# Will this change to a Trainium2 kernel pass its check?

The kernel runs 3 model parts in a row (amd135, samvit, qwen05) on the 8 cores of one Trainium2 chip. It is written with Tile and Bass and kept as a source tree under src/, which a build step joins into one file. The check builds it, runs it in the instruction-level simulator with the race detector on, and compares the outputs with a reference. The source before the change passes.

## The change

~~~diff
--- a/src/amd135/attend.py
+++ b/src/amd135/attend.py
@@ -1,7 +1,6 @@
 from src.amd135 import columns, gather, scores
 from src.amd135.config import GROUPS, ORDER, WINDOWS
 from src.common import out, pe, softmax
-from src.common.kinds import ACT
 BEHIND = {(0, 0): [7], (0, 1): [8], (0, 2): [9], (0, 3): [10, 11], (1, 0): [12], (1, 1): [13], (1, 2): [14]}
 def unit(k, r, i):
     kind, j = ORDER[i]
@@ -39,5 +38,4 @@
     for g in range(GROUPS):
         for w in range(WINDOWS):
             softmax.weights(k, 12 * r + 4 * g + w, 128 - 32 * w, 32 if w == 1 else 0)
-    k.act.preload_act_table(ACT.Silu)
 
--- a/src/amd135/config.py
+++ b/src/amd135/config.py
@@ -1,6 +1,5 @@
 LAYERS = 2
 LOADS = 7
-EPS = 1e-6
 PAIRS = 6
 GROUPS = 3
 WINDOWS = 4
--- a/src/amd135/mlp.py
+++ b/src/amd135/mlp.py
@@ -1,5 +1,6 @@
 from src.amd135.plan import down, gate, up
 from src.common.kinds import ACT, ALU
+from src.common.norm import EXP_LOG
 from src.common.pe import flips, wide
 from src.common.stream import row
 UNITS = 4
@@ -50,6 +51,7 @@
         last.then_inc(s.dn, 1)
 def act(k, r):
     t, s, a = k.t, k.s, k.act
+    a.preload_act_table(ACT.Silu)
     a.wait_ge(s.rs, 2 * r + 2)
     a.wait_ge(s.hk, 8)
     for j in range(UNITS + 1):
@@ -65,7 +67,7 @@
             a.wait_ge(s.th, 4 * r + j)
             dst = t.hidT[:, 4 * j - 4 : 4 * j].rearrange("p c n -> p (c n)")
             a.copy(dst, t.bank16(6 + (j - 1) % 2)[:, 0:512]).then_inc(s.hT2, 1)
-    a.preload_act_table(ACT.Exp)
+    a.preload_act_table_set(EXP_LOG)
 def dve(k, r):
     t, s, v = k.t, k.s, k.dve
     for j in range(UNITS):
--- a/src/common/consts.py
+++ b/src/common/consts.py
@@ -1,6 +1,6 @@
 import numpy as np
 from concourse import bass
-from src.common.kinds import ALU, BF, CORES, F32, NEG, P
+from src.common.kinds import ALU, CORES, EPS, NEG, P
 GAINS = [
     ("samvit_g_a", 24, 6), ("samvit_b_a", 30, 6), ("samvit_g_m", 36, 6), ("samvit_b_m", 42, 6),
 ]
@@ -41,7 +41,7 @@
     v.tensor_copy(t.eye[:], t.tabA[:].rearrange("p (n f) -> p n f", n=3))
     v.tensor_copy(t.vecs[:, 0:24], t.gains[:, 0:24])
     v.tensor_copy(t.x[:], t.xb[:])
-    nc.gpsimd.memset(t.stat[:, 15:16], -0.5)
+    nc.gpsimd.memset(t.stat[:, 3:4], EPS)
     keys = t.tabB[:].rearrange("p (r j i) -> p r j i", r=CORES, j=4)
     nc.gpsimd.iota(keys, [[16, CORES], [128, 4], [1, 16]], base=0, channel_multiplier=0, allow_small_or_imprecise_dtypes=True)
     nc.gpsimd.memset(t.vA[:], 1.0)
--- a/src/common/kinds.py
+++ b/src/common/kinds.py
@@ -6,5 +6,6 @@
 X = mybir.AxisListType.X
 P = 128
 CORES = 8
+EPS = 1e-6
 NEG = -(2.0**100)
 
--- a/src/common/norm.py
+++ b/src/common/norm.py
@@ -1,23 +1,24 @@
 from src.common.kinds import ACT, ALU
 from src.common.pe import flips, warm
-def rms(k, n, gains, eps):
+EXP_LOG = "natural_log_exp_and_others"
+def rms(k, n, gains):
     t, s = k.t, k.s
     k.act.wait_ge(s.xb, n)
     if n and n % 2 == 0:
         k.act.wait_ge(s.lpx, 8 * n)
     k.act.activation(t.ra[:], t.xb[:], ACT.Square, scale=768.0**-0.5, accum_out=t.stat[:, 0:1]).then_inc(s.ss, 1)
+    k.act.wait_ge(s.ss, n + 1)
+    root(k, n, t.stat[:, 0:1], t.stat[:, 1:2]).then_inc(s.rs, 1)
     turn(k, n, n)
     for half in range(2):
         k.dve.wait_ge(s.tp, 2 * n + half + 1)
         src = t.bank16(6 + half)[:, 0:384].rearrange("p (c n) -> p c n", c=3)
         k.dve.tensor_tensor(t.hT[:, 3 * half : 3 * half + 3], src, gains(3 * half, 3 * half + 3), ALU.mult).then_inc(s.ht, 1)
-    root(k, n, eps)
-def root(k, n, eps):
-    t, s = k.t, k.s
-    k.pool.wait_ge(s.ss, n + 1)
-    k.pool.tensor_scalar(t.stat[:, 2:3], t.stat[:, 0:1], eps, None, ALU.add).then_inc(s.st3, 1)
-    k.pool.wait_ge(s.st3, n + 1)
-    k.pool.tensor_tensor(t.stat[:, 1:2], t.stat[:, 2:3], t.stat[:, 15:16], ALU.pow).then_inc(s.rs, 1)
+def root(k, n, mean, over, scale=1.0):
+    t, s, a = k.t, k.s, k.act
+    a.activation(over, mean, ACT.Ln, bias=t.stat[:, 3:4], scale=scale).then_inc(s.st3, 1)
+    a.wait_ge(s.st3, n + 1)
+    return a.activation(over, over, ACT.Exp, scale=-0.5)
 def turn(k, n, ready):
     t, s = k.t, k.s
     if n:
@@ -27,7 +28,7 @@
         flips(k.pe, t.bank16(6 + half), t.xb, 3 * half, 3, t.eye[:, 0], 6).then_inc(s.tp, 1)
     if n:
         warm(k, 3, 2)
-def layer(k, n, i, need, rows, gain, bias, eps):
+def layer(k, n, i, need, rows, gain, bias):
     t, s, v = k.t, k.s, k.dve
     v.wait_ge(*need)
     st = t.lnst
@@ -36,10 +37,8 @@
     last.then_inc(s.bn, 1)
     v.wait_ge(s.bn, 2 * i + 1)
     v.bn_aggr(st[:, 12:14], st[:, 0:12]).then_inc(s.bn, 1)
-    k.pool.wait_ge(s.bn, 2 * i + 2)
-    k.pool.tensor_scalar(st[:, 14:15], st[:, 13:14], eps, None, ALU.add).then_inc(s.st3, 1)
-    k.pool.wait_ge(s.st3, n + 1)
-    k.pool.tensor_tensor(st[:, 15:16], st[:, 14:15], t.stat[:, 15:16], ALU.pow).then_inc(s.rs, 1)
+    k.act.wait_ge(s.bn, 2 * i + 2)
+    root(k, n, st[:, 13:14], st[:, 15:16]).then_inc(s.rs, 1)
     v.wait_ge(s.rs, n + 1)
     v.tensor_scalar(t.xb[:], rows[:], st[:, 12:13], st[:, 15:16], ALU.subtract, ALU.mult).then_inc(s.xb, 1)
     turn(k, n, n + 1)
--- a/src/qwen05/config.py
+++ b/src/qwen05/config.py
@@ -1,4 +1,3 @@
-EPS = 1e-6
 WIDTH, CHUNKS = 896, 7
 FIRST_LOAD = 21
 HIDDEN = 608
--- a/src/qwen05/finish.py
+++ b/src/qwen05/finish.py
@@ -4,6 +4,7 @@
     k.pool.memset(k.t.yq[:], 0.0).then_inc(k.s.qg, 1)
 def emit(k):
     t, s, v = k.t, k.s, k.dve
+    v.wait_ge(s.qg, 1)
     v.wait_ge(s.y2a, 64)
     for n, done in ((4, 29), (2, 30), (1, 31)):
         v.tensor_tensor(t.yq[:, 0:n], t.yq[:, 0:n], t.yq[:, n : 2 * n], ALU.add).then_inc(s.qd, 1)
--- a/src/qwen05/mix.py
+++ b/src/qwen05/mix.py
@@ -6,7 +6,7 @@
 def products(k):
     t, s, pe = k.t, k.s, k.pe
     n = FIRST_LOAD + 6
-    pe.wait_ge(s.qa, 2)
+    pe.wait_ge(s.qa, 3)
     pe.wait_ge(s.ld[n % 10], 32 * (n // 10 + 1))
     w = t.qw[:].rearrange("p a (k j g) -> p a k j g", k=4, j=8)
     for bk in range(4):
--- a/src/qwen05/mlp.py
+++ b/src/qwen05/mlp.py
@@ -17,11 +17,12 @@
     last.then_inc(s.qp, 1)
 def gates(k):
     t, s = k.t, k.s
+    k.act.preload_act_table(ACT.Silu)
     k.act.wait_ge(s.qp, 14)
     for rows, cols in ((128, slice(0, 64)), (96, slice(64, 80))):
         last = k.act.activation(t.sq[0:rows, cols], t.bank(4)[0:rows, cols], ACT.Silu)
     last.then_inc(s.qa, 1)
-    k.dve.wait_ge(s.qa, 3)
+    k.dve.wait_ge(s.qa, 5)
     for rows, cols in ((128, slice(0, 64)), (96, slice(64, 80))):
         last = k.dve.tensor_tensor(t.hq[0:rows, cols], t.bank(5)[0:rows, cols], t.sq[0:rows, cols], ALU.mult)
     last.then_inc(s.qd, 1)
--- a/src/qwen05/norm.py
+++ b/src/qwen05/norm.py
@@ -1,6 +1,7 @@
 from src.common.kinds import ALU, X
-from src.qwen05.config import CHUNKS, EPS, WIDTH
-def emit(k, x, gains, out, pe, dve, pool):
+from src.common.norm import root
+from src.qwen05.config import CHUNKS, WIDTH
+def emit(k, x, gains, out, pe, dve, act, n):
     t, s, v = k.t, k.s, k.dve
     g = t.vecs[:, gains : gains + CHUNKS].unsqueeze(2).broadcast_to([128, CHUNKS, 2])
     v.wait_ge(s.qd, dve)
@@ -11,11 +12,9 @@
     k.pe.matmul(sums, t.ones32[:], t.qs[:].rearrange("p c b -> p (c b)"), start=True, stop=True).then_inc(s.qp, 1)
     v.wait_ge(s.qp, pe + 1)
     v.tensor_reduce(t.qm[:, 0:2], sums.rearrange("p (c b) -> p b c", b=2), X, ALU.add).then_inc(s.qd, 1)
-    k.pool.wait_ge(s.qd, dve + 3)
-    k.pool.tensor_scalar(t.qm[:, 2:4], t.qm[:, 0:2], 1.0 / WIDTH, EPS, ALU.mult, ALU.add).then_inc(s.qg, 1)
-    k.pool.wait_ge(s.qg, pool + 1)
-    k.pool.tensor_tensor(t.qm[:, 4:6], t.qm[:, 2:4], t.stat[:, 15:16].broadcast_to([128, 2]), ALU.pow).then_inc(s.qg, 1)
-    v.wait_ge(s.qg, pool + 2)
+    k.act.wait_ge(s.qd, dve + 3)
+    root(k, n, t.qm[:, 0:2], t.qm[:, 4:6], 1.0 / WIDTH).then_inc(s.qa, 1)
+    v.wait_ge(s.qa, act + 1)
     r = t.qm[:, 4:6].unsqueeze(1).broadcast_to([128, CHUNKS, 2])
     v.tensor_tensor(out, t.qa[:], r, ALU.mult).then_inc(s.qd, 1)
 
--- a/src/qwen05/out.py
+++ b/src/qwen05/out.py
@@ -21,6 +21,7 @@
     k.pe.transpose(t.bank16(1)[0:14, 0:128], flat(t.ph), t.eye[:, 0]).then_inc(s.qp, 1)
     k.dve.wait_ge(s.qp, 12)
     k.dve.tensor_copy(t.pt[0:14], t.bank16(1)[0:14, 0:128]).then_inc(s.qd, 1)
+    k.pool.wait_ge(s.qg, 1)
     k.pool.wait_ge(s.qd, 25)
     exchange.gather(k, t.pgt[0:14], t.pt[0:14], s.pga, s.lpg)
     exchange.gather(k, t.pgx[:], flat(t.px), s.pgb, s.lpg)
--- a/src/qwen05/scores.py
+++ b/src/qwen05/scores.py
@@ -53,5 +53,4 @@
     k.act.wait_ge(s.qp, 7)
     k.act.activation(t.qw[:], both[:, :, 0:N], ACT.Exp, scale=0.125).then_inc(s.qa, 1)
     k.act.activation(t.qwn[0:2], both[0:2, :, N : N + 14], ACT.Exp, scale=0.125).then_inc(s.qa, 1)
-    k.act.preload_act_table(ACT.Silu)
 
--- a/src/samvit/attend.py
+++ b/src/samvit/attend.py
@@ -1,5 +1,4 @@
 from src.common import out, pe, softmax
-from src.common.kinds import ACT
 from src.common.pe import add
 from src.samvit.config import AT, FIRST_COLUMNS, FIRST_UNIT, ORDER, ROUND
 HALVES = (slice(0, 64), slice(64, 128))
@@ -85,5 +84,4 @@
     softmax.mixed(k, 3 * ROUND + 2, 2, FIRST_COLUMNS + 3)
     for g in range(3):
         softmax.weights(k, FIRST_COLUMNS + g, 128)
-    k.act.preload_act_table(ACT.Gelu_apprx_tanh)
 
--- a/src/samvit/config.py
+++ b/src/samvit/config.py
@@ -1,4 +1,3 @@
-EPS = 1e-6
 ROUND = 2
 LOADS, FIRST_LOAD = 7, 14
 GROUPS = 3
--- a/src/samvit/mlp.py
+++ b/src/samvit/mlp.py
@@ -1,4 +1,5 @@
 from src.common.kinds import ACT
+from src.common.norm import EXP_LOG
 from src.common.pe import flips, wide
 from src.common.stream import row
 from src.samvit.config import B_DOWN, B_UP, GU0, HID0, NORM
@@ -53,12 +54,13 @@
         last.then_inc(s.dn, 1)
 def act(k):
     t, s, a = k.t, k.s, k.act
+    a.preload_act_table(ACT.Gelu_apprx_tanh)
     for j in range(UNITS):
         a.wait_ge(s.gu, GU0 + j + 1)
         if j >= 2:
             a.wait_ge(s.th, HID0 + j - 1)
         a.activation(t.hid[:, j % 2], t.pair(j % 2)[:, 0:768], ACT.Gelu_apprx_tanh).then_inc(s.hid, 1)
-    a.preload_act_table(ACT.Exp)
+    a.preload_act_table_set(EXP_LOG)
 def dve(k):
     t, s, v = k.t, k.s, k.dve
     for j in range(UNITS):
--- a/src/schedule.py
+++ b/src/schedule.py
@@ -1,6 +1,6 @@
 from src import feed
 from src.amd135 import attend, finish, gather, mlp, plan, qkv
-from src.amd135.config import EPS, LAYERS
+from src.amd135.config import LAYERS
 from src.common import consts, halves, norm, out, pe
 from src.common.kinds import BF, CORES, P
 from src.qwen05 import begin, cache
@@ -39,7 +39,7 @@
         for r in range(LAYERS):
             if r == 0:
                 pe.warm(k, 5, 18)
-            norm.rms(k, 2 * r, consts.gain(k, 6 * r), EPS)
+            norm.rms(k, 2 * r, consts.gain(k, 6 * r))
             if r == 0:
                 consts.build_turns(k)
             qkv.products(k, r)
@@ -58,7 +58,7 @@
             out.product(k, r, 1, weight)
             out.residual(k, r, 2 * r + 1)
             gather.release(k, r)
-            norm.rms(k, 2 * r + 1, consts.gain(k, 12 + 6 * r), EPS)
+            norm.rms(k, 2 * r + 1, consts.gain(k, 12 + 6 * r))
             halves.swap_rows(k, r, True)
             if r == 1:
                 consts.build_later(k)
@@ -76,7 +76,7 @@
     with k.tc.tile_critical(done=k.ended(tensors, (s.ep, s.ea, s.ev, s.eg, s.es))):
         feed.late(k)
         k.pe.wait_ge(s.xb, 4)
-        norm.layer(k, sam_config.NORM, 0, (s.xa, 16), k.t.xs, sam_config.G_A, sam_config.B_A, sam_config.EPS)
+        norm.layer(k, sam_config.NORM, 0, (s.xa, 16), k.t.xs, sam_config.G_A, sam_config.B_A)
         sam_finish.begin(k)
         sam_qkv.products(k)
         sam_qkv.leave(k)
@@ -90,7 +90,7 @@
         out.turned(k, sam_config.ROUND, 1)
         out.product(k, sam_config.ROUND, 1, weight)
         out.residual(k, sam_config.ROUND)
-        norm.layer(k, sam_config.NORM + 1, 1, (s.x, sam_config.X0 + 1), k.t.x, sam_config.G_M, sam_config.B_M, sam_config.EPS)
+        norm.layer(k, sam_config.NORM + 1, 1, (s.x, sam_config.X0 + 1), k.t.x, sam_config.G_M, sam_config.B_M)
         halves.swap_rows(k, sam_config.ROUND, False)
         sam_mlp.emit(k)
         halves.send_part(k, sam_config.ROUND)
@@ -105,7 +105,7 @@
     tensors = k.used(QWEN05)
     with k.tc.tile_critical(done=k.ended(tensors, (s.ep, s.ea, s.ev, s.eg, s.es))):
         begin.emit(k)
-        q_norm.emit(k, t.qx[:], q_config.G_A, t.qh[:], 1, 1, 0)
+        q_norm.emit(k, t.qx[:], q_config.G_A, t.qh[:], 1, 1, 0, 6)
         q_finish.clear(k)
         q_qkv.products(k)
         q_qkv.turns(k)
@@ -115,7 +115,7 @@
         q_mix.products(k)
         q_mix.leave(k)
         q_out.product(k)
-        q_norm.emit(k, t.px[:], q_config.G_M, t.ph[:], 10, 20, 3)
+        q_norm.emit(k, t.px[:], q_config.G_M, t.ph[:], 10, 20, 3, 7)
         q_out.gather(k)
         q_mlp.products(k)
         q_mlp.gates(k)
@@ -126,7 +126,7 @@
         for arm in k.pool.switch_core_id(n=128):
             if arm.logical % 8 == 0:
                 k.pool.wait_ge(s.lhq, 8)
-        k.close((s.qp, 16), (s.qa, 3), (s.qd, 33))
+        k.close((s.qp, 16), (s.qa, 5), (s.qd, 33))
 def run(k):
     nc = k.nc
     k.y1_all = nc.dram_tensor("y1_all", [P, CORES, 768], BF)
~~~

## Review

The diff moves the qwen05 root from the pool engine to the act engine, so qg loses increments and qa gains two. This grep asks for the lines of src/ that use s.qg, s.qa, s.st3 or s.rs, an indexed stat, t.qa or yq.

~~~text
$ grep -rnE 's\.(qg|qa|st3|rs)\b|stat\[|t\.qa\b|"(qg|qa|st3|rs)"|yq' src
src/qwen05/mix.py:9:    pe.wait_ge(s.qa, 2)
src/qwen05/norm.py:8:    v.tensor_tensor(t.qa[:], x, g, ALU.mult).then_inc(s.qd, 1)
src/qwen05/norm.py:15:    k.pool.tensor_scalar(t.qm[:, 2:4], t.qm[:, 0:2], 1.0 / WIDTH, EPS, ALU.mult, ALU.add).then_inc(s.qg, 1)
src/qwen05/norm.py:16:    k.pool.wait_ge(s.qg, pool + 1)
src/qwen05/norm.py:17:    k.pool.tensor_tensor(t.qm[:, 4:6], t.qm[:, 2:4], t.stat[:, 15:16].broadcast_to([128, 2]), ALU.pow).then_inc(s.qg, 1)
src/qwen05/norm.py:18:    v.wait_ge(s.qg, pool + 2)
src/qwen05/norm.py:20:    v.tensor_tensor(out, t.qa[:], r, ALU.mult).then_inc(s.qd, 1)
src/qwen05/mlp.py:23:    last.then_inc(s.qa, 1)
src/qwen05/mlp.py:24:    k.dve.wait_ge(s.qa, 3)
src/qwen05/mlp.py:41:    sends.to_rank0(k, lambda r: t.yq[:, r], t.yp[:], s.y2a, s.ly2, 8)
src/qwen05/finish.py:4:    k.pool.memset(k.t.yq[:], 0.0).then_inc(k.s.qg, 1)
src/qwen05/finish.py:9:        v.tensor_tensor(t.yq[:, 0:n], t.yq[:, 0:n], t.yq[:, n : 2 * n], ALU.add).then_inc(s.qd, 1)
src/qwen05/finish.py:13:    y = t.yq[:, 0].rearrange("p (c r b) -> p c r b", c=CHUNKS, b=2)
src/qwen05/scores.py:54:    k.act.activation(t.qw[:], both[:, :, 0:N], ACT.Exp, scale=0.125).then_inc(s.qa, 1)
src/qwen05/scores.py:55:    k.act.activation(t.qwn[0:2], both[0:2, :, N : N + 14], ACT.Exp, scale=0.125).then_inc(s.qa, 1)
src/schedule.py:25:QWEN05 = """ring eye vecs turn ones ones32 mnew stat kpos xq pgh pgx yq qx qa qs qm qh qk qc qg qn vt ma mb mc nm d28 qw qwn rq qo mx
src/schedule.py:129:        k.close((s.qp, 16), (s.qa, 3), (s.qd, 33))
src/common/norm.py:8:    k.act.activation(t.ra[:], t.xb[:], ACT.Square, scale=768.0**-0.5, accum_out=t.stat[:, 0:1]).then_inc(s.ss, 1)
src/common/norm.py:18:    k.pool.tensor_scalar(t.stat[:, 2:3], t.stat[:, 0:1], eps, None, ALU.add).then_inc(s.st3, 1)
src/common/norm.py:19:    k.pool.wait_ge(s.st3, n + 1)
src/common/norm.py:20:    k.pool.tensor_tensor(t.stat[:, 1:2], t.stat[:, 2:3], t.stat[:, 15:16], ALU.pow).then_inc(s.rs, 1)
src/common/norm.py:40:    k.pool.tensor_scalar(st[:, 14:15], st[:, 13:14], eps, None, ALU.add).then_inc(s.st3, 1)
src/common/norm.py:41:    k.pool.wait_ge(s.st3, n + 1)
src/common/norm.py:42:    k.pool.tensor_tensor(st[:, 15:16], st[:, 14:15], t.stat[:, 15:16], ALU.pow).then_inc(s.rs, 1)
src/common/norm.py:43:    v.wait_ge(s.rs, n + 1)
src/common/halves.py:8:        k.pool.wait_ge(s.rs, 2 * i + 2)
src/common/halves.py:9:        jobs.append((t.rB[:], t.stat[:, 1:2], s.rx, 16))
src/common/arena.py:61:    ("yq", [8, 112], F32, "@kt"),
src/common/arena.py:63:    ("qa", [7, 2], F32, "@pT+64"),
src/common/arena.py:69:    ("qg", [14, 2], BF, "@pT+512"),
src/common/consts.py:44:    nc.gpsimd.memset(t.stat[:, 15:16], -0.5)
src/amd135/mlp.py:53:    a.wait_ge(s.rs, 2 * r + 2)
src/amd135/mlp.py:62:            over = (t.stat[:, 1:2], t.rB[:])[j // 2]
src/amd135/mlp.py:76:        up_, over = t.bank(2 * (j % 2) + 1), (t.stat[:, 1:2], t.rB[:])[j // 2]
src/amd135/qkv.py:57:    v.wait_ge(s.rs, 2 * r + 1)
src/amd135/qkv.py:58:    v.tensor_scalar(t.csr[:], t.cs[:], t.stat[:, 1:2], None, ALU.mult).then_inc(s.cs, 1)
src/amd135/qkv.py:73:    a.wait_ge(s.rs, 2 * r + 1)
src/amd135/qkv.py:83:    a.activation(t.vA[:, :, 0:64], src, ACT.Copy, scale=t.stat[:, 1:2]).then_inc(s.va, 1)
~~~

The grep showed the semaphore qg used only in qwen05/norm.py and qwen05/finish.py, with yq placed at "@kt" in arena.py:61 and stat listed in schedule.py:25. The qwen05 memset of yq loses the norm wait on qd ahead of it on pool. What encloses and orders the critical sections in schedule.py?

~~~text
$ cat -n src/schedule.py | sed -n '10,89p'
10	from src.qwen05 import mlp as q_mlp
11	from src.qwen05 import norm as q_norm
12	from src.qwen05 import out as q_out
13	from src.qwen05 import qkv as q_qkv
14	from src.qwen05 import scores as q_scores
15	from src.samvit import attend as sam_attend
16	from src.samvit import config as sam_config
17	from src.samvit import finish as sam_finish
18	from src.samvit import mlp as sam_mlp
19	from src.samvit import plan as sam_plan
20	from src.samvit import qkv as sam_qkv
21	from src.samvit import swap
22	AMD135 = """knock ring kg vg kt eye mask maskw vecs cs csr x xb hT ra rb kr qr kT vA qT mE mL mT pT rs4 mix mixT sg hid hidT stat
23	xs brow hank turn mnew tabT vrow gains hank32 cs2 tq tabB kn hB rB pr po"""
24	SAMVIT = "knock ring eye vecs brow hank x xb hT kT vA qT mE mT pT rs4 mix mixT hid hidT stat lnst xs kp vp kn kpos xq hB pr po"
25	QWEN05 = """ring eye vecs turn ones ones32 mnew stat kpos xq pgh pgx yq qx qa qs qm qh qk qc qg qn vt ma mb mc nm d28 qw qwn rq qo mx
26	ph px pt pgt sq hq yp yb yo"""
27	def first_meeting(k):
28	    t, nc = k.t, k.nc
29	    nc.gpsimd.memset(t.knock[:], 0.0)
30	    with k.tc.collective(replica_groups=[list(range(CORES))], shared_outs=[t.knocks[:]], sems=1) as cc:
31	        inc = cc.remote_dma_broadcast_einops(t.knocks[:], t.knock[:], remote_sem=cc.sems[0], repeat="R p f -> S p R f")
32	        cc.wait_inc(cc.sems[0], inc, acquire=[t.knocks[:]], block_collective=True)
33	def amd135(k):
34	    s = k.s
35	    shared = [d[:, :, :] for d in (*k.keys_all[0].values(), *k.keys_all[1].values(), *k.values_all[0], *k.values_all[1])]
36	    tensors = k.used(AMD135) + shared
37	    with k.tc.tile_critical(done=k.ended(tensors, (s.ep, s.ea, s.ev, s.eg, s.es))):
38	        feed.early(k)
39	        for r in range(LAYERS):
40	            if r == 0:
41	                pe.warm(k, 5, 18)
42	            norm.rms(k, 2 * r, consts.gain(k, 6 * r), EPS)
43	            if r == 0:
44	                consts.build_turns(k)
45	            qkv.products(k, r)
46	            qkv.turns(k, r)
47	            qkv.leave(k, r)
48	            if r == 0:
49	                consts.build_masks(k)
50	            gather.keys_and_values(k, r)
51	            if r == 0:
52	                consts.spread_bias(k)
53	            attend.emit(k, r)
54	            weight = lambda c, r=r: plan.narrow(r, plan.WO + c)
55	            out.product(k, r, 0, weight)
56	            out.turn(k, r, 1)
57	            out.turned(k, r, 1)
58	            out.product(k, r, 1, weight)
59	            out.residual(k, r, 2 * r + 1)
60	            gather.release(k, r)
61	            norm.rms(k, 2 * r + 1, consts.gain(k, 12 + 6 * r), EPS)
62	            halves.swap_rows(k, r, True)
63	            if r == 1:
64	                consts.build_later(k)
65	            mlp.emit(k, r)
66	            halves.send_part(k, r)
67	            halves.residual(k, r, 2 * r + 2, r < LAYERS - 1)
68	        finish.hand_over(k, 2 * LAYERS)
69	        for sem, n in ((s.lk, 48 * LAYERS), (s.lv, 64 * LAYERS), (s.crl, 16 * LAYERS)):
70	            k.pool.wait_ge(sem, n)
71	        k.pool.wait_ge(s.lxa, 16)
72	        k.close((s.dn, 4), (s.po, 2), (s.xb, 4))
73	def samvit(k):
74	    s = k.s
75	    tensors = k.used(SAMVIT) + [k.y0_all[:, :, :], k.y1_all[:, :, :]]
76	    with k.tc.tile_critical(done=k.ended(tensors, (s.ep, s.ea, s.ev, s.eg, s.es))):
77	        feed.late(k)
78	        k.pe.wait_ge(s.xb, 4)
79	        norm.layer(k, sam_config.NORM, 0, (s.xa, 16), k.t.xs, sam_config.G_A, sam_config.B_A, sam_config.EPS)
80	        sam_finish.begin(k)
81	        sam_qkv.products(k)
82	        sam_qkv.leave(k)
83	        swap.keys_and_values(k)
84	        swap.send_input(k)
85	        cache.turn(k)
86	        sam_attend.emit(k)
87	        weight = lambda i: sam_plan.narrow(sam_plan.WO + i)
88	        out.product(k, sam_config.ROUND, 0, weight, (sam_qkv.bias(k, sam_config.B_O), k.t.brow))
89	        out.turn(k, sam_config.ROUND, 1)
~~~

The earlier grep put yq at "@kt" in arena.py:61 and stat in consts.py:44. Which tiles share bytes with yq, and how is the arena laid out around kt and stat?

~~~text
$ cat -n src/common/arena.py | sed -n '1,80p'
1	from concourse import mybir
2	from src.common.kinds import BF, F32, P
3	BYTES = {BF: 2, F32: 4}
4	RING, SLOT = 10, 6144
5	ROWS = [
6	    ("ring", [RING, SLOT], BF, None),
7	    ("kg", [3, 8, 256], BF, None),
8	    ("vg", [8, 780], BF, None),
9	    ("kt", [6, 1024], BF, None),
10	    ("eye", [3, P], BF, None),
11	    ("mask", [8, 64], BF, None),
12	    ("maskw", [2, P], BF, None),
13	    ("vecs", [96], F32, None),
14	    ("brow", [768], BF, None),
15	    ("cs", [4, 32], F32, None),
16	    ("csr", [4, 32], F32, None),
17	    ("hank", [2, 6, 256], BF, None),
18	    ("turn", [5, P], BF, None),
19	    ("ones", [P], BF, None),
20	    ("ones32", [P], F32, None),
21	    ("mnew", [14], BF, None),
22	    ("tabT", [640], F32, None),
23	    ("vrow", [P], BF, None),
24	    ("gains", [76], BF, None),
25	    ("x", [768], F32, None),
26	    ("xb", [768], BF, None),
27	    ("hT", [6, P], BF, None),
28	    ("ra", [768], BF, None),
29	    ("rb", [768], BF, None),
30	    ("kr", [768], BF, None),
31	    ("qr", [768], BF, None),
32	    ("kT", [6, P], BF, None),
33	    ("vA", [12, 65], BF, None),
34	    ("qT", [6, P], BF, None),
35	    ("mE", [3, 66], BF, None),
36	    ("mL", [6], BF, None),
37	    ("mT", [3, P], BF, None),
38	    ("pT", [4, 2, 512], BF, None),
39	    ("rs4", [3, 4], F32, None),
40	    ("mix", [768], BF, None),
41	    ("mixT", [6, P], BF, None),
42	    ("sg", [2, 512], BF, "@pT"),
43	    ("hid", [2, 768], BF, "@pT+4096"),
44	    ("hidT", [24, P], BF, None),
45	    ("stat", [16], F32, None),
46	    ("lnst", [16], F32, None),
47	    ("hank32", [6, 352], BF, "@hidT"),
48	    ("hB", [6, P], BF, "@kr"),
49	    ("rB", [1], F32, None),
50	    ("pr", [768], F32, "@mix"),
51	    ("po", [768], F32, "@ra"),
52	    ("xs", [768], BF, "@qr"),
53	    ("kp", [2, 768], BF, "@kt"),
54	    ("vp", [2, 780], BF, "@kt+3072"),
55	    ("kn", [4, 1024], BF, "@kg"),
56	    ("kpos", [4, 8, P], BF, "@vg"),
57	    ("xq", [768], BF, "@kg+8192"),
58	    ("pgh", [8, 14], BF, "@pT+6208"),
59	    ("pgx", [8, 14], F32, "@vg+8192"),
60	    ("pgt", [8, P], BF, "@kg+9984"),
61	    ("yq", [8, 112], F32, "@kt"),
62	    ("qx", [7, 2], F32, "@pT"),
63	    ("qa", [7, 2], F32, "@pT+64"),
64	    ("qs", [7, 2], F32, "@pT+128"),
65	    ("qm", [8], F32, "@pT+192"),
66	    ("qh", [7, 2], BF, "@pT+256"),
67	    ("qk", [9, 2], BF, "@pT+320"),
68	    ("qc", [30], F32, "@pT+384"),
69	    ("qg", [14, 2], BF, "@pT+512"),
70	    ("qn", [2], BF, "@pT+576"),
71	    ("vt", [P], BF, "@pT+640"),
72	    ("ma", [28], F32, "@pT+896"),
73	    ("mb", [28], F32, "@pT+1024"),
74	    ("mc", [28], BF, "@pT+1152"),
75	    ("nm", [1], F32, "@pT+1216"),
76	    ("d28", [28], BF, "@pT+1280"),
77	    ("qw", [2, 224], BF, "@pT+1344"),
78	    ("qwn", [2, 14], BF, "@pT+2240"),
79	    ("rq", [28], F32, "@pT+2304"),
80	    ("qo", [7, 2], BF, "@pT+2432"),
~~~

The lines showed yq placed over kp and part of vp, and the amd135 section wrapped in tile_critical with ended, used and close; samvit shows the same opening, and its end lies past line 89. QWEN05's clear and part of its emission order come from the diff. Where are ended, used, close, q_finish.clear and the stat, lnst, kp, vp users?

~~~text
$ grep -rnE 'def (ended|used|close|clear|begin|emit)|tile_critical|semaphore|sems|t\.(kp|vp|stat|lnst|ma|yq)\b|preload_act|ACT\.[A-Z]' src
src/qwen05/norm.py:3:def emit(k, x, gains, out, pe, dve, pool):
src/qwen05/norm.py:17:    k.pool.tensor_tensor(t.qm[:, 4:6], t.qm[:, 2:4], t.stat[:, 15:16].broadcast_to([128, 2]), ALU.pow).then_inc(s.qg, 1)
src/qwen05/mlp.py:22:        last = k.act.activation(t.sq[0:rows, cols], t.bank(4)[0:rows, cols], ACT.Silu)
src/qwen05/mlp.py:41:    sends.to_rank0(k, lambda r: t.yq[:, r], t.yp[:], s.y2a, s.ly2, 8)
src/qwen05/finish.py:3:def clear(k):
src/qwen05/finish.py:4:    k.pool.memset(k.t.yq[:], 0.0).then_inc(k.s.qg, 1)
src/qwen05/finish.py:5:def emit(k):
src/qwen05/finish.py:9:        v.tensor_tensor(t.yq[:, 0:n], t.yq[:, 0:n], t.yq[:, n : 2 * n], ALU.add).then_inc(s.qd, 1)
src/qwen05/finish.py:13:    y = t.yq[:, 0].rearrange("p (c r b) -> p c r b", c=CHUNKS, b=2)
src/qwen05/begin.py:2:def emit(k):
src/qwen05/scores.py:27:        v.tensor_reduce((t.ma, t.mb)[a][:].rearrange("p (k g) -> p k g", k=4), src, X, ALU.max).then_inc(s.qd, 1)
src/qwen05/scores.py:29:    v.tensor_tensor(t.mc[:], t.ma[:], t.mb[:], ALU.max).then_inc(s.qd, 1)
src/qwen05/scores.py:54:    k.act.activation(t.qw[:], both[:, :, 0:N], ACT.Exp, scale=0.125).then_inc(s.qa, 1)
src/qwen05/scores.py:55:    k.act.activation(t.qwn[0:2], both[0:2, :, N : N + 14], ACT.Exp, scale=0.125).then_inc(s.qa, 1)
src/qwen05/scores.py:56:    k.act.preload_act_table(ACT.Silu)
src/samvit/mlp.py:8:def emit(k):
src/samvit/mlp.py:60:        a.activation(t.hid[:, j % 2], t.pair(j % 2)[:, 0:768], ACT.Gelu_apprx_tanh).then_inc(s.hid, 1)
src/samvit/mlp.py:61:    a.preload_act_table(ACT.Exp)
src/samvit/swap.py:6:    sends.to_pair(k, t.kp, t.kT[:].rearrange("p c n -> p (c n)"), s.pk, s.lpk)
src/samvit/swap.py:8:    sends.to_pair(k, t.vp, t.vA[:].rearrange("p h e -> p (h e)"), s.pv, s.lpv)
src/samvit/plan.py:18:def used(s):
src/samvit/finish.py:2:def begin(k):
src/samvit/attend.py:10:    keys = t.kp[:].rearrange("p u (h i) -> p h u i", h=6)
src/samvit/attend.py:40:                add(pe, out_, t.kp[h, u, 128 * hp : 128 * hp + 128], t.qT[h, hp], start=hd == 0 and u == 0)
src/samvit/attend.py:65:                last = add(pe, out_, lhsT, t.vp[:, u, v0 : v0 + 65], start=hl == 0 and u == 0, stop=hl == 3 and u == 1)
src/samvit/attend.py:67:def emit(k):
src/samvit/attend.py:88:    k.act.preload_act_table(ACT.Gelu_apprx_tanh)
src/schedule.py:30:    with k.tc.collective(replica_groups=[list(range(CORES))], shared_outs=[t.knocks[:]], sems=1) as cc:
src/schedule.py:31:        inc = cc.remote_dma_broadcast_einops(t.knocks[:], t.knock[:], remote_sem=cc.sems[0], repeat="R p f -> S p R f")
src/schedule.py:32:        cc.wait_inc(cc.sems[0], inc, acquire=[t.knocks[:]], block_collective=True)
src/schedule.py:37:    with k.tc.tile_critical(done=k.ended(tensors, (s.ep, s.ea, s.ev, s.eg, s.es))):
src/schedule.py:76:    with k.tc.tile_critical(done=k.ended(tensors, (s.ep, s.ea, s.ev, s.eg, s.es))):
src/schedule.py:106:    with k.tc.tile_critical(done=k.ended(tensors, (s.ep, s.ea, s.ev, s.eg, s.es))):
src/schedule.py:141:    with k.tc.tile_critical(done={(k.s.sy, 1): [k.y1_all[:, :, :]]}):
src/common/norm.py:8:    k.act.activation(t.ra[:], t.xb[:], ACT.Square, scale=768.0**-0.5, accum_out=t.stat[:, 0:1]).then_inc(s.ss, 1)
src/common/norm.py:18:    k.pool.tensor_scalar(t.stat[:, 2:3], t.stat[:, 0:1], eps, None, ALU.add).then_inc(s.st3, 1)
src/common/norm.py:20:    k.pool.tensor_tensor(t.stat[:, 1:2], t.stat[:, 2:3], t.stat[:, 15:16], ALU.pow).then_inc(s.rs, 1)
src/common/norm.py:33:    st = t.lnst
src/common/norm.py:42:    k.pool.tensor_tensor(st[:, 15:16], st[:, 14:15], t.stat[:, 15:16], ALU.pow).then_inc(s.rs, 1)
src/common/halves.py:9:        jobs.append((t.rB[:], t.stat[:, 1:2], s.rx, 16))
(60 lines in all)
~~~

A yq hit sits in qwen05/mlp.py:41, where yq is handed to sends.to_rank0 as the destination. Which engine sends it, after which waits, and does the gates code keep the qa counts of the diff?

~~~text
$ cat -n src/qwen05/mlp.py | sed -n '1,45p'
1	from src.common import sends
2	from src.common.kinds import ACT, ALU
3	from src.common.stream import row
4	from src.qwen05.config import BLOCKS, CHUNKS, FIRST_LOAD
5	from src.qwen05.plan import at
6	def products(k):
7	    t, s, pe = k.t, k.s, k.pe
8	    for n in (FIRST_LOAD + 4, FIRST_LOAD + 5):
9	        pe.wait_ge(s.ld[n % 10], 32 * (n // 10 + 1))
10	    pe.wait_ge(s.qd, 26)
11	    for i, name in enumerate(("gate", "up")):
12	        for j, (h0, hn) in enumerate(BLOCKS):
13	            out = t.bank(4 + i)[0:hn, 16 * j : 16 * j + 16].rearrange("p (r b) -> p r b", b=2)
14	            for c in range(CHUNKS):
15	                n, first = at(name, c)
16	                last = pe.matmul(out, row(k, n, first + h0, hn), t.pgh[:, :, 2 * c : 2 * c + 2], start=c == 0, stop=c == CHUNKS - 1)
17	    last.then_inc(s.qp, 1)
18	def gates(k):
19	    t, s = k.t, k.s
20	    k.act.wait_ge(s.qp, 14)
21	    for rows, cols in ((128, slice(0, 64)), (96, slice(64, 80))):
22	        last = k.act.activation(t.sq[0:rows, cols], t.bank(4)[0:rows, cols], ACT.Silu)
23	    last.then_inc(s.qa, 1)
24	    k.dve.wait_ge(s.qa, 3)
25	    for rows, cols in ((128, slice(0, 64)), (96, slice(64, 80))):
26	        last = k.dve.tensor_tensor(t.hq[0:rows, cols], t.bank(5)[0:rows, cols], t.sq[0:rows, cols], ALU.mult)
27	    last.then_inc(s.qd, 1)
28	def down(k):
29	    t, s, pe = k.t, k.s, k.pe
30	    pe.wait_ge(s.qd, 27)
31	    for m in range(CHUNKS):
32	        out = t.bank(6)[:, 16 * m : 16 * m + 16]
33	        for j, (_, hn) in enumerate(BLOCKS):
34	            n, first = at("down", j)
35	            lhsT = k.t.ring[0:hn, n % 10, first + 128 * m : first + 128 * m + 128]
36	            last = pe.matmul(out, lhsT, t.hq[0:hn, 16 * j : 16 * j + 16], start=j == 0, stop=j == 4)
37	    last.then_inc(s.qp, 1)
38	    k.dve.wait_ge(s.qp, 15)
39	    k.dve.tensor_copy(t.yp[:], t.bank(6)[:, 0:112]).then_inc(s.qd, 1)
40	    k.pool.wait_ge(s.qd, 28)
41	    sends.to_rank0(k, lambda r: t.yq[:, r], t.yp[:], s.y2a, s.ly2, 8)
~~~

The grep stopped at 40 of 60 lines and did not place k's ended, used or close; qwen05/mlp.py:40-41 sends from pool after qd 28, and qa totals one, two, one and one under the change, matching 5. Pool loses its ss and bn waits, so halves.py decides the rB and hB sends. Do those sends keep a wait of their own?

~~~text
$ cat -n src/common/halves.py | sed -n '1,60p'
1	from src.common import sends
2	from src.common.kinds import ALU
3	def swap_rows(k, i, rms):
4	    t, s = k.t, k.s
5	    flat = lambda ap: ap[:].rearrange("p c n -> p (c n)")
6	    jobs = [(flat(t.hB), flat(t.hT), s.hx, 16)]
7	    if rms:
8	        k.pool.wait_ge(s.rs, 2 * i + 2)
9	        jobs.append((t.rB[:], t.stat[:, 1:2], s.rx, 16))
10	    k.pool.wait_ge(s.ht, 4 * i + 4)
11	    sends.to_neighbour(k, jobs, s.lhx)
12	def send_part(k, i):
13	    t, s = k.t, k.s
14	    k.act.wait_ge(s.dn, 2 * i + 1)
15	    k.act.copy(t.po[:], t.pair(2)[:, 0:768]).then_inc(s.po, 1)
16	    k.pool.wait_ge(s.po, i + 1)
17	    sends.to_neighbour(k, [(t.pr[:], t.po[:], s.px, 16)], s.lpx)
18	def residual(k, i, ready, more):
19	    t, s, v = k.t, k.s, k.dve
20	    v.wait_ge(s.px, 16 * i + 16)
21	    v.tensor_tensor(t.x[:], t.x[:], t.pr[:], ALU.add).then_inc(s.xr, 1)
22	    v.wait_ge(s.dn, 2 * i + 2)
23	    v.wait_ge(s.xr, i + 1)
24	    v.tensor_tensor(t.xb[:], t.x[:], t.pair(0)[:, 0:768], ALU.add).then_inc(s.xb, 1)
25	    if more:
26	        v.wait_ge(s.xb, ready)
27	        v.tensor_tensor(t.x[:], t.x[:], t.pair(0)[:, 0:768], ALU.add).then_inc(s.x, 1)
~~~

The halves.py lines showed that swap_rows waits on rs itself at line 8 and on ht at line 10, so both sends stay after the root. The norm waits also guarded other pool work. Which operations does pool issue or wait on in the whole source, and where are ended and used defined?

~~~text
$ grep -rnE 'pool|gpsimd|def (ended|used|close|run)|tile_critical|collective|no_gpsimd' src
src/qwen05/norm.py:3:def emit(k, x, gains, out, pe, dve, pool):
src/qwen05/norm.py:14:    k.pool.wait_ge(s.qd, dve + 3)
src/qwen05/norm.py:15:    k.pool.tensor_scalar(t.qm[:, 2:4], t.qm[:, 0:2], 1.0 / WIDTH, EPS, ALU.mult, ALU.add).then_inc(s.qg, 1)
src/qwen05/norm.py:16:    k.pool.wait_ge(s.qg, pool + 1)
src/qwen05/norm.py:17:    k.pool.tensor_tensor(t.qm[:, 4:6], t.qm[:, 2:4], t.stat[:, 15:16].broadcast_to([128, 2]), ALU.pow).then_inc(s.qg, 1)
src/qwen05/norm.py:18:    v.wait_ge(s.qg, pool + 2)
src/qwen05/mlp.py:40:    k.pool.wait_ge(s.qd, 28)
src/qwen05/finish.py:4:    k.pool.memset(k.t.yq[:], 0.0).then_inc(k.s.qg, 1)
src/qwen05/out.py:24:    k.pool.wait_ge(s.qd, 25)
src/samvit/swap.py:5:    k.pool.wait_ge(s.kt, 3 * ROUND + 1)
src/samvit/swap.py:7:    k.pool.wait_ge(s.va, ROUND + 1)
src/samvit/swap.py:11:    k.pool.wait_ge(s.xa, 16)
src/samvit/plan.py:18:def used(s):
src/samvit/finish.py:8:    k.pool.wait_ge(s.xb, 7)
src/schedule.py:29:    nc.gpsimd.memset(t.knock[:], 0.0)
src/schedule.py:30:    with k.tc.collective(replica_groups=[list(range(CORES))], shared_outs=[t.knocks[:]], sems=1) as cc:
src/schedule.py:32:        cc.wait_inc(cc.sems[0], inc, acquire=[t.knocks[:]], block_collective=True)
src/schedule.py:37:    with k.tc.tile_critical(done=k.ended(tensors, (s.ep, s.ea, s.ev, s.eg, s.es))):
src/schedule.py:70:            k.pool.wait_ge(sem, n)
src/schedule.py:71:        k.pool.wait_ge(s.lxa, 16)
src/schedule.py:76:    with k.tc.tile_critical(done=k.ended(tensors, (s.ep, s.ea, s.ev, s.eg, s.es))):
src/schedule.py:101:            k.pool.wait_ge(sem, n)
src/schedule.py:106:    with k.tc.tile_critical(done=k.ended(tensors, (s.ep, s.ea, s.ev, s.eg, s.es))):
src/schedule.py:125:            k.pool.wait_ge(sem, n)
src/schedule.py:126:        for arm in k.pool.switch_core_id(n=128):
src/schedule.py:128:                k.pool.wait_ge(s.lhq, 8)
src/schedule.py:130:def run(k):
src/schedule.py:141:    with k.tc.tile_critical(done={(k.s.sy, 1): [k.y1_all[:, :, :]]}):
src/common/sends.py:4:    for arm in k.pool.switch_core_id(n=NODE):
src/common/sends.py:5:        k.pool.remote_dma(dst(rank(arm)), src, remote_sem=arrived, local_sem=left, **route(arm, 0, engines))
src/common/sends.py:7:            k.pool.sem_inc(arrived, engines * CORES)
src/common/sends.py:9:    for arm in k.pool.switch_core_id(n=NODE):
src/common/sends.py:12:            k.pool.remote_dma(dst[:, r % 2], src, remote_sem=arrived, local_sem=left, **route(arm, target, 8, skip))
src/common/sends.py:14:    for arm in k.pool.switch_core_id(n=NODE):
src/common/sends.py:16:            k.pool.remote_dma(dst, src, remote_sem=arrived, local_sem=left, **route(arm, rank(arm) ^ 1, engines))
src/common/sends.py:18:    for arm in k.pool.switch_core_id(n=NODE):
src/common/sends.py:22:                k.pool.remote_dma(dst, rows, remote_sem=arrived, local_sem=left, **route(arm, target, 1, target))
src/common/norm.py:17:    k.pool.wait_ge(s.ss, n + 1)
src/common/norm.py:18:    k.pool.tensor_scalar(t.stat[:, 2:3], t.stat[:, 0:1], eps, None, ALU.add).then_inc(s.st3, 1)
src/common/norm.py:19:    k.pool.wait_ge(s.st3, n + 1)
(78 lines in all)
~~~

The grep showed pool waits of their own at swap.py:5-11 and samvit/finish.py:8; sends.py:7 raises the count locally with sem_inc, and it stopped at 40 of 78 lines without k's ended or used. How do the three sections close and follow one another in schedule.py, so that yq and kp cannot meet?

~~~text
$ cat -n src/schedule.py | sed -n '88,165p'
88	        out.product(k, sam_config.ROUND, 0, weight, (sam_qkv.bias(k, sam_config.B_O), k.t.brow))
89	        out.turn(k, sam_config.ROUND, 1)
90	        out.turned(k, sam_config.ROUND, 1)
91	        out.product(k, sam_config.ROUND, 1, weight)
92	        out.residual(k, sam_config.ROUND)
93	        norm.layer(k, sam_config.NORM + 1, 1, (s.x, sam_config.X0 + 1), k.t.x, sam_config.G_M, sam_config.B_M, sam_config.EPS)
94	        halves.swap_rows(k, sam_config.ROUND, False)
95	        sam_mlp.emit(k)
96	        halves.send_part(k, sam_config.ROUND)
97	        halves.residual(k, sam_config.ROUND, 7, False)
98	        sam_finish.hand_over(k)
99	        k.sp.wait_ge(s.y0a, 32)
100	        for sem, n in ((s.lpk, 16), (s.lpv, 16), (s.ly0, 4), (s.ly1, 4), (s.lhx, 80), (s.lpx, 48)):
101	            k.pool.wait_ge(sem, n)
102	        k.close((s.dn, 6), (s.po, 3), (s.xb, 7))
103	def qwen05(k):
104	    t, s = k.t, k.s
105	    tensors = k.used(QWEN05)
106	    with k.tc.tile_critical(done=k.ended(tensors, (s.ep, s.ea, s.ev, s.eg, s.es))):
107	        begin.emit(k)
108	        q_norm.emit(k, t.qx[:], q_config.G_A, t.qh[:], 1, 1, 0)
109	        q_finish.clear(k)
110	        q_qkv.products(k)
111	        q_qkv.turns(k)
112	        q_scores.products(k)
113	        q_scores.maxima(k)
114	        q_scores.weights(k)
115	        q_mix.products(k)
116	        q_mix.leave(k)
117	        q_out.product(k)
118	        q_norm.emit(k, t.px[:], q_config.G_M, t.ph[:], 10, 20, 3)
119	        q_out.gather(k)
120	        q_mlp.products(k)
121	        q_mlp.gates(k)
122	        q_mlp.down(k)
123	        q_finish.emit(k)
124	        for sem, n in ((s.lpg, 32), (s.ly2, 8)):
125	            k.pool.wait_ge(sem, n)
126	        for arm in k.pool.switch_core_id(n=128):
127	            if arm.logical % 8 == 0:
128	                k.pool.wait_ge(s.lhq, 8)
129	        k.close((s.qp, 16), (s.qa, 3), (s.qd, 33))
130	def run(k):
131	    nc = k.nc
132	    k.y1_all = nc.dram_tensor("y1_all", [P, CORES, 768], BF)
133	    k.y0_all = nc.dram_tensor("y0_all", [P, CORES, 768], BF)
134	    gather.buffers(k)
135	    first_meeting(k)
136	    consts.load(k)
137	    consts.build(k)
138	    amd135(k)
139	    samvit(k)
140	    first = k.me < 1
141	    with k.tc.tile_critical(done={(k.s.sy, 1): [k.y1_all[:, :, :]]}):
142	        k.sp.wait_ge(k.s.y1a, 32)
143	        k.sp.wait_ge(k.s.pga, 16)
144	        k.sp.clobber_nop([k.sp.lower_ap(k.y1_all[:, :, :])])
145	        k.sp.sem_inc(k.s.sy, 1)
146	    for out_, rows in ((k.outs[0], k.y0_all), (k.outs[1], k.y1_all)):
147	        dst = out_[:, :].rearrange("(r p) f -> p r f", r=CORES)
148	        nc.sync.dma_start(dst, rows[:, :, :], cond=first, bounds_check="skip_entire_dma")
149	    qwen05(k)
150	    nc.sync.dma_start(k.outs[2][:, :], k.t.yo[0:16, :])
~~~

The schedule showed close as the last call inside each section; those lines did not show what ended or close place on pool. Pool work in consts.py was also cut off. Which lines of src/common/consts.py define functions or use gpsimd, pool or the act table?

~~~text
$ grep -rnE 'def |gpsimd|pool|wait_ge\(s\.e|preload' src/common/consts.py
14:def token(i, core):
16:def tables(nc):
28:def load(k):
38:def build(k):
44:    nc.gpsimd.memset(t.stat[:, 15:16], -0.5)
46:    nc.gpsimd.iota(keys, [[16, CORES], [128, 4], [1, 16]], base=0, channel_multiplier=0, allow_small_or_imprecise_dtypes=True)
47:    nc.gpsimd.memset(t.vA[:], 1.0)
48:    nc.gpsimd.memset(t.mE[:], 0.0)
49:    nc.gpsimd.memset(t.mT[:], 0.0)
50:    nc.gpsimd.memset(t.pT[:, 1], 0.0)
51:    nc.gpsimd.memset(t.ones[:], 1.0)
52:    nc.gpsimd.memset(t.ones32[:], 1.0)
53:    nc.gpsimd.memset(t.brow[:], 0.0)
54:def load_turns(k):
59:def load_masks(k):
62:def build_turns(k):
68:def build_masks(k):
76:def load_later(k):
89:def load_bias(k):
95:def spread_bias(k):
97:    k.pool.wait_ge(s.kl, 6)
98:    k.pool.wait_ge(s.lh, 32)
102:            k.pool.tensor_copy(out, src).then_inc(s.hk, 1)
103:            k.pool.wait_ge(s.hk, 4 * a + i + 1)
104:def build_later(k):
118:def gain(k, col):
~~~

The lines put the stat memset, line 44, in build, which schedule.py:137 runs before the first critical section, and spread_bias keeps pool waits on kl, lh and hk. ended and close were not in that file. Where are they defined, and what do they wait on and increment?

~~~text
$ grep -rnE 'def (ended|used|close|__init__)|^class |s\.e[pavgs]\b|\(s, "?e|clobber|getattr|\bed\b|free_semaphore|alloc_semaphore|done=|return \{|zip\(|range_clear|sem_clear' src
src/main.py:6:    return {
src/samvit/plan.py:18:def used(s):
src/schedule.py:37:    with k.tc.tile_critical(done=k.ended(tensors, (s.ep, s.ea, s.ev, s.eg, s.es))):
src/schedule.py:76:    with k.tc.tile_critical(done=k.ended(tensors, (s.ep, s.ea, s.ev, s.eg, s.es))):
src/schedule.py:106:    with k.tc.tile_critical(done=k.ended(tensors, (s.ep, s.ea, s.ev, s.eg, s.es))):
src/schedule.py:141:    with k.tc.tile_critical(done={(k.s.sy, 1): [k.y1_all[:, :, :]]}):
src/schedule.py:144:        k.sp.clobber_nop([k.sp.lower_ap(k.y1_all[:, :, :])])
src/common/ctx.py:3:class Ctx:
src/common/ctx.py:4:    def __init__(self, tc, ins, outs):
src/common/ctx.py:10:    def used(self, names):
src/common/ctx.py:11:        return [getattr(self.t, n)[:] for n in names.split()] + [p[:] for p in self.t.pairs]
src/common/ctx.py:12:    def ended(self, tensors, engines):
src/common/ctx.py:13:        return {(sem, 1): tensors for sem in engines}
src/common/ctx.py:14:    def close(self, pe, act, dve):
src/common/ctx.py:18:        for eng, sem in ((self.pe, s.ep), (self.act, s.ea), (self.dve, s.ev), (self.pool, s.eg), (self.sp, s.es)):
src/common/arena.py:98:class Arena:
src/common/arena.py:99:    def __init__(self, nc):
src/common/signals.py:15:class Signals:
src/common/signals.py:16:    def __init__(self, tc, slots):
src/common/signals.py:18:            setattr(self, name, tc.alloc_semaphore(name))
src/common/signals.py:19:        self.ka = [[tc.alloc_semaphore(f"ka{r}{g}") for g in range(3)] for r in range(2)]
src/common/signals.py:20:        self.vr, self.vf = ([[tc.alloc_semaphore(f"{n}{r}{w}") for w in range(4)] for r in range(2)] for n in ("vr", "vf"))
src/common/signals.py:21:        self.kf = [[tc.alloc_semaphore(f"kf{r}{g}") for g in range(3)] for r in range(2)]
src/common/signals.py:22:        self.ld = [tc.alloc_semaphore(f"ld{i}") for i in range(slots)]
src/amd135/plan.py:20:def used(s, r):
src/build.py:6:module's names by string (globals(), getattr on a module), assignments to another module's names.
src/build.py:43:class Module:
src/build.py:44:    def __init__(self, name):
src/build.py:52:            if ours and (n not in self.tree.body or getattr(n, "level", 0)):
src/build.py:85:        at = f"{path_of(self.name)}:{getattr(n, 'lineno', 0)}"
src/build.py:116:            outer = [*a.defaults, *filter(None, a.kw_defaults), *getattr(n, "decorator_list", ())]
src/build.py:117:            outer += [x for x in (*(y.annotation for y in args), getattr(n, "returns", None)) if x]
~~~

The grep showed ended at src/common/ctx.py:12-13, naming one count per engine for all the declared tiles, and close at line 14, covering all five engines at line 18. The change also calls preload_act_table_set with natural_log_exp_and_others. Does the library know that call and that set name?

~~~text
$ grep -rnE 'preload_act_table|natural_log_exp|def tile_critical' lib/concourse
(library or docs, not printed)
~~~

The earlier grep placed close at src/common/ctx.py:14. The pool memset of yq in qwen05 now has no qd wait ahead of it. Does close make pool and the other engines finish before the following section can start?

~~~text
$ cat -n src/common/ctx.py | sed -n '1,32p'
1	from src.common.arena import RING, Arena
2	from src.common.signals import Signals
3	class Ctx:
4	    def __init__(self, tc, ins, outs):
5	        nc = tc.nc
6	        self.tc, self.nc, self.ins, self.outs = tc, nc, ins, outs
7	        self.pe, self.act, self.dve, self.pool, self.sp = nc.tensor, nc.scalar, nc.vector, nc.gpsimd, nc.sync
8	        self.t = Arena(nc)
9	        self.s = Signals(tc, RING)
10	    def used(self, names):
11	        return [getattr(self.t, n)[:] for n in names.split()] + [p[:] for p in self.t.pairs]
12	    def ended(self, tensors, engines):
13	        return {(sem, 1): tensors for sem in engines}
14	    def close(self, pe, act, dve):
15	        s = self.s
16	        for eng, last in ((self.pe, pe), (self.act, act), (self.dve, dve)):
17	            eng.wait_ge(*last)
18	        for eng, sem in ((self.pe, s.ep), (self.act, s.ea), (self.dve, s.ev), (self.pool, s.eg), (self.sp, s.es)):
19	            eng.sem_inc(sem, 1)
~~~

The last lines showed that close makes PE, act and DVE meet their last counts and makes all five engines increment an end count, and the library has preload_act_table_set in bass_core_rust.pyi and names the set natural_log_exp_and_others in act_sets.py. Pool passes schedule.py:100-101 (lpx 48) before it can reach the yq memset. What the check shows is the remaining question, with the imports that consts.py drops unread.

## Verdict

1. The reciprocal root moves from pool (pow) to act (Ln, then Exp). Pool loses the ss, bn and qd waits of the norms; qa gains two increments, qg keeps one.
2. qa: norm 1, scores.py:54-55 make 2 and 3, second norm 4, Silu 5. The waits 1, 3, 4, 5 and the close at 5 match. st3 reaches n+1 with n 0 to 7, its increments all in root. Closed.
3. yq: the memset was covered by wait_ge(qg, 4) on pool and by DVE's wait for 5, both in the second norm. Now pool waits qg 1 before the gather in out.py, and DVE waits qg 1 before finish.py:9. Remote writes follow mlp.py:40-41. That rank 0's gather precedes them rests on the gather of all ranks, likely, with exchange unread.
4. yq lies on kp and vp (arena.py:53-61). Pool first passes lpx 48 at schedule.py:100-101, whose third send follows po and dn (halves.py:14-17), after attention. Closed.
5. stat 1: swap_rows waits rs (halves.py:8), act waits xb n and, at n=2, lpx 16 before the rewrite. stat column 3 is set in build, before the sections; the grep shows no other user among its printed lines.
6. Act root waits on its own counts in rms and on DVE's bn in layer; no cycle was seen.
7. Open: table set contents and the BF and F32 imports dropped from consts.py; both weighed as likely harmless.

Forecast: passes.

## The check

~~~text
tile_stack_amd135_samvit_qwen05.py: 44 modules, 1763 lines
Relative error of output 0 in the simulator: 5.972e-03
Relative error of output 1 in the simulator: 7.597e-03
Relative error of output 2 in the simulator: 8.339e-03
1 passed
~~~

## What the pass rests on

The kernel passed, so the set and the dropped imports did no harm in this run. The pool wait on qg before the gather of out.py seems to carry the order of the yq memset against the writes from other cores. Which ranks write yq, and who raises y2a on the rest?

~~~text
$ cat -n src/common/sends.py | sed -n '1,24p'
1	from src.common.kinds import CORES
2	from src.common.routes import NODE, rank, route
3	def to_rank0(k, dst, src, arrived, left, engines):
4	    for arm in k.pool.switch_core_id(n=NODE):
5	        k.pool.remote_dma(dst(rank(arm)), src, remote_sem=arrived, local_sem=left, **route(arm, 0, engines))
6	        if rank(arm):
7	            k.pool.sem_inc(arrived, engines * CORES)
8	def to_pair(k, dst, src, arrived, left):
9	    for arm in k.pool.switch_core_id(n=NODE):
10	        r = rank(arm)
11	        for target, skip in ((r, 0), (r ^ 1, 8)):
12	            k.pool.remote_dma(dst[:, r % 2], src, remote_sem=arrived, local_sem=left, **route(arm, target, 8, skip))
13	def to_neighbour(k, jobs, left):
14	    for arm in k.pool.switch_core_id(n=NODE):
15	        for dst, src, arrived, engines in jobs:
16	            k.pool.remote_dma(dst, src, remote_sem=arrived, local_sem=left, **route(arm, rank(arm) ^ 1, engines))
17	def deal(k, dst, src, arrived, left):
18	    for arm in k.pool.switch_core_id(n=NODE):
19	        if rank(arm) == 0:
20	            for target in range(CORES):
21	                rows = src[4 * target : 4 * target + 4]
22	                k.pool.remote_dma(dst, rows, remote_sem=arrived, local_sem=left, **route(arm, target, 1, target))
~~~

The question on yq's writers goes with this one on the guard. Which waits stand around the added pool wait on qg in out.py, and what would still order the memset without it?

~~~text
$ cat -n src/qwen05/out.py | sed -n '1,36p'
1	from src.common import exchange
2	from src.common.kinds import ALU
3	from src.common.stream import row
4	from src.qwen05.config import CHUNKS
5	from src.qwen05.plan import at
6	def product(k):
7	    t, s, pe = k.t, k.s, k.pe
8	    pe.wait_ge(s.qd, 19)
9	    out = t.bank(2)[:, 0:14].rearrange("p (m b) -> p m b", b=2)
10	    for m in range(CHUNKS):
11	        for c in range(CHUNKS):
12	            n, first = at("o", c)
13	            last = pe.matmul(out[:, m], row(k, n, first + 128 * m, 128), t.qo[:, c], start=c == 0, stop=c == CHUNKS - 1)
14	    last.then_inc(s.qp, 1)
15	    k.dve.wait_ge(s.qp, 10)
16	    k.dve.tensor_tensor(t.px[:], t.qx[:], out, ALU.add).then_inc(s.qd, 1)
17	def gather(k):
18	    t, s = k.t, k.s
19	    flat = lambda ap: ap[:].rearrange("p c b -> p (c b)")
20	    k.pe.wait_ge(s.qd, 24)
21	    k.pe.transpose(t.bank16(1)[0:14, 0:128], flat(t.ph), t.eye[:, 0]).then_inc(s.qp, 1)
22	    k.dve.wait_ge(s.qp, 12)
23	    k.dve.tensor_copy(t.pt[0:14], t.bank16(1)[0:14, 0:128]).then_inc(s.qd, 1)
24	    k.pool.wait_ge(s.qg, 1)
25	    k.pool.wait_ge(s.qd, 25)
26	    exchange.gather(k, t.pgt[0:14], t.pt[0:14], s.pga, s.lpg)
27	    exchange.gather(k, t.pgx[:], flat(t.px), s.pgb, s.lpg)
28	    k.pe.wait_ge(s.pga, 16)
29	    for r in range(8):
30	        last = k.pe.transpose(t.bank16(3)[:, 14 * r : 14 * r + 14], t.pgt[0:14, r], t.eye[0:14, 0, 0:14])
31	    last.then_inc(s.qp, 1)
32	    k.dve.wait_ge(s.qp, 13)
33	    k.dve.tensor_copy(t.pgh[:].rearrange("p r n -> p (r n)"), t.bank16(3)[:, 0:112]).then_inc(s.qd, 1)
~~~

The lines showed that sends.py:5 writes yq on rank 0 from each rank's arm, that line 7 raises y2a locally on nonzero ranks, and that the pool waits at out.py:24-25 stand just before the gathers. Does anything still order the yq memset before those writes when line 24 is gone?

The wait on qg at src/qwen05/out.py:24 makes pool observe the end of its yq memset before it starts the gathers; the later sends to rank 0's yq follow them. Without it, the pool wait on qd 25 covers DVE work that never observed the memset, and DVE's own qg wait in finish.py precedes the sums, after the sends. On rank 0, the memset of yq and the arriving remote writes to the same bytes should then be unordered, so the race detector should report a write-write data race.

~~~diff
--- a/src/qwen05/out.py
+++ b/src/qwen05/out.py
@@ -21,7 +21,6 @@
     k.pe.transpose(t.bank16(1)[0:14, 0:128], flat(t.ph), t.eye[:, 0]).then_inc(s.qp, 1)
     k.dve.wait_ge(s.qp, 12)
     k.dve.tensor_copy(t.pt[0:14], t.bank16(1)[0:14, 0:128]).then_inc(s.qd, 1)
-    k.pool.wait_ge(s.qg, 1)
     k.pool.wait_ge(s.qd, 25)
     exchange.gather(k, t.pgt[0:14], t.pt[0:14], s.pga, s.lpg)
     exchange.gather(k, t.pgx[:], flat(t.px), s.pgb, s.lpg)
~~~

Data race: RaceCondition on rank 0 (worker 1), on the bytes of yq, between the pool memset of src/qwen05/finish.py:4 and a remote_dma write of src/common/sends.py:5. The build succeeds.

~~~text
tile_stack_amd135_samvit_qwen05.py: 44 modules, 1762 lines
E   concourse.bass_interp.WorkerRaceCondition: Worker process crashed during simulation: 1 (exit code 1)
E   Worker 1 raised bass_rust.RaceCondition: Multi-core race on timed_kernel/yq_149: prior op issued by core 0, current op issued by core 0 (detected on core 0)
E   WRITE(timed_kernel/yq_149) without proper synchronization with prior op WRITE(timed_kernel/yq_149) which is core 0 Pool instruction #36, but this WRITE is only synchronized with core 0 Pool instructions through #35.
E   Prior Instruction I-6450 :  PL Memset wait:S[ea]>=2 out=[dt.float32@timed_kernel/yq_149_set:[[896, 128], [1, 896]]] mode=Const constant=0  update:S[qg]++1 layer=timed_kernel
E   Current Instruction I-6909 :  PL RemoteDMAHostgenTriggerAnt out=[dt.float32@timed_kernel/yq_149_set:[[896, 128], [1, 112]]] in=[dt.float32@timed_kernel/yp_175_set:[[112, 128], [1, 112]]] local_sem_update=SyncUpdate(sync_type='semaphore', id=178, ant_name='ly2', update_mode='sem-add-imm', update_value=8, update_reg=None) dma_engine_masks=[255] alu_ops=[0] n_srcs=[1] n_dsts=[1] dst_core_ids=[4] dst_routing_ids=[0] dst_write_sems=[177] dst_write_sem_names=['y2a'] src_core_ids=[256] src_read_sems=[256] src_read_sem_names=['']  layer=timed_kernel
E   Prior WRITE AP: PhysicalAccessPattern(ap=[[896, 128], [1, 896]], offset=0, dtype=dt.float32, dynamic_ap_info=None, memref='timed_kernel/yq_149', memsetref='timed_kernel/yq_149_set', shape_register=None, bass_ap=None)
E   Current WRITE AP: PhysicalAccessPattern(ap=[[896, 128], [1, 112]], offset=0, dtype=dt.float32, dynamic_ap_info=None, memref='timed_kernel/yq_149', memsetref='timed_kernel/yq_149_set', shape_register=None, bass_ap=None)
E   Shadow view of prior WRITE:1474
E   Shadow view of current WRITE:2061
E   Prior Instruction Traceback:
E     File "test_sim_stack_amd135_samvit_qwen05.py", line 1161, in test_tile_stack_amd135_samvit_qwen05
E       _rtest()
E     File "test_sim_stack_amd135_samvit_qwen05.py", line 867, in test_tile_stack_amd135_samvit_qwen05
E       _ret = tile_stack_amd135_samvit_qwen05_kernel(tc, ins, outs)
E     File "src/main.py:20, in tile_stack_amd135_samvit_qwen05_kernel
E       schedule__run(common_ctx__Ctx(tc, ins, outs))
E     File "src/schedule.py:149, in schedule__run
E       schedule__qwen05(k)
E     File "src/schedule.py:109, in schedule__qwen05
E       qwen05_finish__clear(k)
E     File "src/qwen05/finish.py:4, in qwen05_finish__clear
E       k.pool.memset(k.t.yq[:], 0.0).then_inc(k.s.qg, 1)
E   Current Instruction Traceback:
E     File "test_sim_stack_amd135_samvit_qwen05.py", line 1161, in test_tile_stack_amd135_samvit_qwen05
E       _rtest()
E     File "test_sim_stack_amd135_samvit_qwen05.py", line 867, in test_tile_stack_amd135_samvit_qwen05
E       _ret = tile_stack_amd135_samvit_qwen05_kernel(tc, ins, outs)
E     File "src/main.py:20, in tile_stack_amd135_samvit_qwen05_kernel
E       schedule__run(common_ctx__Ctx(tc, ins, outs))
E     File "src/schedule.py:149, in schedule__run
E       schedule__qwen05(k)
E     File "src/schedule.py:122, in schedule__qwen05
E       qwen05_mlp__down(k)
E     File "src/qwen05/mlp.py:42, in qwen05_mlp__down
E       common_sends__to_rank0(k, lambda r: t.yq[:, r], t.yp[:], s.y2a, s.ly2, 8)
E     File "src/common/sends.py:5, in common_sends__to_rank0
E       k.pool.remote_dma(dst(common_routes__rank(arm)), src, remote_sem=arrived, local_sem=left, **common_routes__route(arm, 0, engines))
E   caused by RuntimeError: in instruction I-6909: OpDebugInfo(OpDebugInfoData { op_name: None, tensorizer_id: None, filename: Some("tile_stack_amd135_samvit_qwen05.py"), lineno: Some(1043), bass_funcname: Some("common_sends__to_rank0"), kernel_name: Some("test_tile_stack_amd135_samvit_qwen05:timed_kernel"), 
1 failed
~~~

## Why

The change passes with the memset of yq (src/qwen05/finish.py:4) ordered before the sends to yq of src/common/sends.py:5. The memset increments qg, and pool waits for qg 1 at src/qwen05/out.py:24, ahead of the gathers and the send. With only that wait removed, worker 1 raised RaceCondition: core 0's own RemoteDMA write to yq was synchronized with its Pool instructions through #35, while the memset was #36. The runs do not isolate the writes from the other cores, the qa counts, DVE's qg wait or the table sets. In these runs, memset and later send, both on pool, raced without a pool wait on qg between them, and passed where pool waited for a qg count that included the memset, as the source before did in its second norm.

Read before the verdict: src/schedule.py:10-89, src/common/arena.py:1-80, src/qwen05/mlp.py:1-45, src/common/halves.py:1-60, src/schedule.py:88-165, src/common/ctx.py:1-32.
